# Will this change to a Trainium2 kernel pass its check?

The kernel runs 3 model parts in a row (amd135, samvit, qwen05) on the 8 cores of one Trainium2 chip. It is written with Tile and Bass and kept as a source tree under src/, which a build step joins into one file. The check builds it, runs it in the instruction-level simulator with the race detector on, and compares the outputs with a reference. The source before the change passes.

## The change

~~~diff
--- a/src/amd135/attention.py
+++ b/src/amd135/attention.py
@@ -59,12 +59,12 @@
         softmax.normalize(self.env, mix[:], self.o[j][:], st[:, 4:7], st[:, 8:11])
         flat = mix[:].rearrange("p h e -> p (h e)")
         self.talk.send(0, lambda r: [(SETS[r % 2][j], mixed[:, n * (r // 2) : n * (r // 2 + 1)], flat)], WIDE, last=j == 0)
-def run(env, l, window):
+def run(env, l, meanwhile):
     mixed = env.arena[f"a{l}.mixed"]
     with env.exchange.open([mixed], sems=1) as talk:
         t = Attention(env, l, talk)
         t.scores(0, 1)
-        env.stream.open(window, t.first)
+        meanwhile(t.first)
         t.low(0), t.low(1)
         t.scores(2)
         t.low(2)
--- a/src/amd135/ffn.py
+++ b/src/amd135/ffn.py
@@ -6,7 +6,7 @@
 from src.common.order import alternate
 from src.common.routes import WHOLE
 ORDER = ((OWN, 0), (OTHER, 0), (OTHER, 1), (OWN, 1))
-def run(env, l, xb):
+def run(env, l, xb, window):
     a, pre = env.arena, f"a{l}."
     hT, st = [a[f"{pre}h{i}T"] for i in range(2)], [a[f"{pre}fst{i}"] for i in range(2)]
     hidT = [a[f"{pre}hid{i}T"] for i in range(2)]
@@ -19,15 +19,17 @@
         ffn.share(talk, 1, st[OWN][:, 0:2], st[OTHER][:, 0:2])
         talk.wait(0, WHOLE, [hT[OTHER][:]])
         talk.wait(1, WHOLE, [st[OTHER][:]])
+        ps = {}
         for k, (who, g) in enumerate(ORDER):
-            ps = []
             for i, n in enumerate(("gate", "up")):
-                ps.append(a.banks(f"{pre}ps_{n}", 2 * ((k + 1) % 2) + i, [P, HALF], F32))
-                project(env, ps[i], hT[who], [env.stream.get(f"{pre}w_{n}{g}")])
+                ps[n] = a.banks(f"{pre}ps_{n}", 2 * ((k + 1) % 2) + i, [P, HALF], F32)
+                first = project(env, ps[n], hT[who], [env.stream.get(f"{pre}w_{n}{g}")])
+                if k == 1 and i == 0:
+                    env.stream.open(window, first)
                 if i == 0 and k:
                     _fold(env, pre, k - 1, hidT)
-            ffn.gated(env, ps[0][:], ps[1][:], a[f"{pre}silu{k % 2}"][:], a[f"{pre}hid{k % 2}"][:], st[who][:, 1:2])
-        env.stream.free(*(f"{pre}w_{n}{g}" for n in ("gate", "up") for g in range(GROUPS)))
+            ffn.gated(env, ps["gate"][:], ps["up"][:], a[f"{pre}silu{k % 2}"][:], a[f"{pre}hid{k % 2}"][:], st[who][:, 1:2])
+        env.stream.free(*(f"{pre}w_{n}{g}" for g in range(GROUPS) for n in ("gate", "up")))
         weights = [env.stream.get(f"{pre}w_down{g}") for g in range(GROUPS)]
         last = lambda: _fold(env, pre, len(ORDER) - 1, hidT)
         ffn.finish(env, talk, 2, pre[:-1], xb, hidT, weights, (6, 2), last)
--- a/src/amd135/loads.py
+++ b/src/amd135/loads.py
@@ -1,7 +1,7 @@
 from src.amd135.config import GROUPS, KEY
 from src.common.matmul import HALF
 from src.common.stream import matrix
-ATTENTION, MERGE = 43, 62
+START, ATTENTION, MERGE, HIDDEN = 14, 28, 7, 42
 def loads(env, l):
     w = lambda n: env.ins[f"{KEY}_w_{n}"][l]
     some = lambda n, ap: matrix(f"a{l}.w_{n}", ap)
--- a/src/amd135/merge.py
+++ b/src/amd135/merge.py
@@ -5,10 +5,10 @@
 def run(env, l, window):
     a, pre = env.arena, f"a{l}."
     mixT = a[pre + "mixT"]
-    transpose_halves(env, pre + "psM", (4, 5), a[pre + "mixed"], mixT, CHUNKS)
+    first = transpose_halves(env, pre + "psM", (4, 5), a[pre + "mixed"], mixT, CHUNKS)
+    env.stream.open(window, first)
     ps = a.banks(pre + "ps_o", 0, [P, D], F32)
-    first = project(env, ps, mixT, [env.stream.get(pre + "w_o")])
+    project(env, ps, mixT, [env.stream.get(pre + "w_o")])
     env.stream.free(pre + "w_o")
-    env.stream.open(window, first)
     env.residual.rounded(ps[:], a[pre + "xm"][:], env.dve)
 
--- a/src/amd135/qkv.py
+++ b/src/amd135/qkv.py
@@ -3,15 +3,15 @@
 from src.common.env import ACT, BF16, CORES, F32, P
 from src.common.matmul import project
 from src.common.routes import PAIR, QUAD
-def run(env, l, meanwhile=None):
+def run(env, l, window, meanwhile):
     a, pre = env.arena, f"a{l}."
     kT, v, qT = a[pre + "kT"], a[pre + "v"], a[pre + "qT"]
     xb, hT = a[pre + "xb"], a[pre + "hT"]
     with env.exchange.open([kT, v, qT], sems=3) as talk:
-        norm.rms_features(env, pre + "psT", xb, hT, lambda c: env.columns["a"].col("g_a", l * CHUNKS + c), (6, 7))
+        first = norm.rms_features(env, pre + "psT", xb, hT, lambda c: env.columns["a"].col("g_a", l * CHUNKS + c), (6, 7))
+        env.stream.open(window, first)
         env.residual.settle()
-        if meanwhile:
-            meanwhile(env)
+        meanwhile()
         scale = norm.rms_scale(env, xb[:], a[pre + "junk"][:], a[pre + "stats"], EPS)
         ps = {n: _project(env, l, n, hT, bank) for n, bank in (("q", 0), ("k", 2), ("v", 4))}
         for n in "qk":
--- a/src/common/ffn.py
+++ b/src/common/ffn.py
@@ -20,7 +20,7 @@
 def share(talk, sem, mine, theirs, last=False):
     talk.send(sem, lambda r: [(r ^ 1, theirs, mine)], WHOLE, last=last)
 def down(env, pre, hidT, weights, bank):
-    out = env.arena.banks(f"{pre}.ps_down", bank, [P, weights[0].shape[1] * weights[0].shape[3]], F32)
+    out = env.arena.banks(f"{pre}.ps_down", bank, [P, weights[0].shape[2]], F32)
     project(env, out, hidT, weights)
     return out
 def finish(env, talk, sem, pre, xb, hidT, weights, banks, last):
--- a/src/common/matmul.py
+++ b/src/common/matmul.py
@@ -5,14 +5,7 @@
 def column_groups(width):
     return [(c, min(c + HALF, width)) for c in range(0, width, HALF)]
 def project(env, ps, hT, weights):
-    n, first = weights[0].shape[3], None
-    for lo, hi in column_groups(weights[0].shape[1] * n):
-        pairs, c = [], 0
-        for w in weights:
-            for k in range(w.shape[2]):
-                pairs.append((hT[:, c, :], w[:, lo // n : hi // n, k, :]))
-                c += 1
-        m = accumulate(env, ps[:, lo:hi], pairs)
-        first = first or m
-    return first
+    chunks = [(w, k) for w in weights for k in range(w.shape[1])]
+    cols = column_groups(weights[0].shape[2])
+    return [accumulate(env, ps[:, lo:hi], [(hT[:, c, :], w[:, k, lo:hi]) for c, (w, k) in enumerate(chunks)]) for lo, hi in cols][0]
 
--- a/src/common/norm.py
+++ b/src/common/norm.py
@@ -2,7 +2,7 @@
 from src.common.root import inverse_root
 from src.common.transpose import transpose_affine
 def rms_features(env, name, xb, hT, gain, banks):
-    transpose_affine(env, name, banks, xb, hT, gain, None, xb.shape[1] // 128)
+    return transpose_affine(env, name, banks, xb, hT, gain, None, xb.shape[1] // 128)
 def rms_scale(env, xb, junk, stats, eps):
     env.act.activation(junk, xb, ACT.Square, scale=xb.shape[1] ** -0.5, accum_out=stats[:, 0:1])
     inverse_root(env, stats[:, 1:2], stats[:, 0:1], eps)
@@ -17,6 +17,6 @@
     env.dve.bn_aggr(out=st[:, 0:2], in_=st[:, 2:14])
     inverse_root(env, st[:, 14:15], st[:, 1:2], eps)
     env.dve.tensor_scalar(out=xn[:], in0=x[:], scalar1=st[:, 0:1], scalar2=st[:, 14:15], op0=ALU.subtract, op1=ALU.mult)
-    transpose_affine(env, f"{pre}.psT", banks, xn, hT, gain, bias, d // 128)
-    return hT
+    first = transpose_affine(env, f"{pre}.psT", banks, xn, hT, gain, bias, d // 128)
+    return hT, first
 
--- a/src/common/rows.py
+++ b/src/common/rows.py
@@ -2,7 +2,7 @@
     c = 0
     for tile, ap in vectors:
         n = tile.shape[1]
-        env.sp.dma_start(out=row[:, c : c + n], in_=ap.unsqueeze(0))
+        env.pool.dma_start(out=row[:, c : c + n], in_=ap.unsqueeze(0))
         c += n
 def repeat(env, row, tiles):
     c = 0
--- a/src/common/stream.py
+++ b/src/common/stream.py
@@ -4,11 +4,6 @@
 from src.common.order import after
 DEPTH = 8
 LANDED = 16
-BLOCK = 256
-def matrix(name, w, n=BLOCK):
-    blocks, chunks = w.shape[1] // n, w.shape[0] // P
-    source = [((slice(None), b), w[:, b * n : (b + 1) * n].rearrange("(c p) n -> p c n", p=P)) for b in range(blocks)]
-    return Load(name, (P, blocks, chunks, n), source)
 @dataclass(frozen=True)
 class Load:
     name: str
@@ -21,6 +16,8 @@
         for d in self.shape[1:]:
             n *= d
         return -(-n // 32) * 32
+def matrix(name, w):
+    return Load(name, (P, w.shape[0] // P, w.shape[1]), w.rearrange("(c p) n -> p c n", p=P))
 class Stream:
     def __init__(self, env, base, size):
         self.env, self.base, self.size = env, base, size
--- a/src/common/transpose.py
+++ b/src/common/transpose.py
@@ -2,23 +2,25 @@
 from src.common.order import copy_on
 def blocks_to_psum(env, name, bank, src, blocks):
     ps = env.arena.banks(name, bank, [P, len(blocks), P], BF16)
-    for i, c in enumerate(blocks):
-        env.pe.transpose(ps[:, i, :], src[:, c * P : (c + 1) * P], env.consts.ident[:])
-    return ps
+    return ps, [env.pe.transpose(ps[:, i, :], src[:, c * P : (c + 1) * P], env.consts.ident[:]) for i, c in enumerate(blocks)][0]
 def transpose_plain(env, name, bank, src, dst, n, engine):
-    ps = blocks_to_psum(env, name, bank, src, range(n))
+    ps, _ = blocks_to_psum(env, name, bank, src, range(n))
     copy_on(env, engine, dst, ps[:])
 def transpose_halves(env, name, banks, src, dst, n):
+    firsts = []
     for bank, engine, blocks in zip(banks, ("act", "dve"), (range(n // 2), range(n // 2, n))):
-        ps = blocks_to_psum(env, name, bank, src, blocks)
+        ps, first = blocks_to_psum(env, name, bank, src, blocks)
         copy_on(env, engine, dst[:, blocks.start : blocks.stop, :], ps[:])
+        firsts.append(first)
+    return firsts[0]
 def transpose_affine(env, name, banks, src, dst, gain, bias, n):
     halves = (range(n // 2), range(n // 2, n))
-    ps = [blocks_to_psum(env, name, bank, src, blocks) for bank, blocks in zip(banks, halves)]
+    ps, firsts = zip(*(blocks_to_psum(env, name, bank, src, blocks) for bank, blocks in zip(banks, halves)))
     for i in range(n // 2):
         c = halves[0][i]
         env.act.activation(dst[:, c, :], ps[0][:, i, :], ACT.Identity, scale=gain(c), bias=bias(c) if bias else 0.0)
         c = halves[1][i]
         op1 = dict(scalar2=bias(c), op1=ALU.add) if bias else dict(scalar2=None)
         env.dve.tensor_scalar(out=dst[:, c, :], in0=ps[1][:, i, :], scalar1=gain(c), op0=ALU.mult, **op1)
+    return firsts[0]
 
--- a/src/qwen05/inputs.py
+++ b/src/qwen05/inputs.py
@@ -2,7 +2,7 @@
 from src.common.root import inverse_root
 from src.common.routes import PAIR
 from src.qwen05.config import CHUNKS, D, EPS, MINE, OLD, SEQS
-def run(env):
+def run(env, meanwhile):
     a = env.arena
     xs, x2, y = a["q.xs"], a["q.x2"], a["s.y"]
     ps = a.banks("q.psX", 0, [P, OLD // P, SEQS], F32)
@@ -12,6 +12,7 @@
         env.dve.tensor_copy(out=xs[:, :, : CHUNKS - 1, :], in_=ps[:].rearrange("p c (r b) -> p r c b", b=MINE))
         env.dve.tensor_copy(out=xs[:, :, CHUNKS - 1, :], in_=ps[:, 0, :].rearrange("p (r b) -> p r b", b=MINE))
         talk.send(0, lambda r: [(to, x2[:], xs[:, to]) for to in range(CORES)] if r == 0 else [])
+        meanwhile()
         talk.wait(0, PAIR, [x2[:]])
     env.dve.tensor_copy(out=a["q.x2f"][:], in_=x2[:])
 def scales(env, x, sq, tokens, st):
--- a/src/qwen05/plan.py
+++ b/src/qwen05/plan.py
@@ -11,7 +11,7 @@
         b("kraw", (P, MINE, KV, BLOCKS * E), BF16, CACHED, "s.qkv"),
         b("v", (P, MINE, KV, BLOCKS * E), BF16, CACHED, "q.attn"),
         b("kT", (P, MINE, PAST), BF16, "s.qkv", "q.attn"),
-        b("wq", (P, CHUNKS, G, KV * E), BF16, "s.ffn", "q.qkv"),
+        b("wq", (P, CHUNKS, G, KV * E), BF16, "q.in", "q.qkv"),
         b("pick", (P, SEQS), BF16, LOADED, "q.in"),
         b("turn", (P, P), BF16, LOADED, "q.qkv"),
         b("mine", (P, MINE), F32, LOADED, "q.attn"),
--- a/src/qwen05/setup.py
+++ b/src/qwen05/setup.py
@@ -1,7 +1,7 @@
 from src.common.columns import Columns, vector_rows
 from src.common.env import ALU, BF16, P
 from src.common.order import alternate, copy_on
-from src.qwen05.config import BLOCKS, E, KEY, KV, MINE, SEQS
+from src.qwen05.config import BLOCKS, CHUNKS, E, KEY, KV, MINE, SEQS
 def inputs(env):
     a, pool, ins = env.arena, env.pool, env.ins
     named = lambda n: ins[f"{KEY}_{n}"]
@@ -9,7 +9,7 @@
     vectors.append(("b_qk", named("b_q").rearrange("(k g e) -> g k e", k=KV, e=E)))
     vectors.append(("b_k", vector_rows(named("b_k"))))
     vectors += [(n, named(n).partition_broadcast(4).rearrange("r a e -> a r e")) for n in ("cos", "sin")]
-    env.columns["q"] = Columns(env, "q", vectors, env.sp)
+    env.columns["q"] = Columns(env, "q", vectors, env.pool)
     pick, turn, mine = a["q.pick"], a["q.turn"], a["q.mine"]
     pool.memset(pick[:], 0.0)
     pool.affine_select(out=pick[:], in_=pick[:], compare_op=ALU.not_equal, fill=1.0, base=-1, pattern=[[-2, SEQS]], channel_multiplier=1)
@@ -25,12 +25,14 @@
         pool.memset(mine[64 * b : 64 * b + 64, b : b + 1], 1.0)
     pool.memset(a["q.qT"][:], 0.0)
     pool.memset(a["q.parts"][:], 0.0)
-    env.sp.dma_start(out=a["q.b_v"][:], in_=env.ins[f"{KEY}_b_v"].partition_broadcast(MINE))
-def pair_heads(env, c):
-    src = env.stream.get("q.w_q")[:, c, :].rearrange("p (k g e) -> p k g e", k=KV, e=E)
-    dst = env.arena["q.wq"][:, c].rearrange("p g (k e) -> p k g e", k=KV)
-    for k in range(KV):
-        env.dve.tensor_copy(out=dst[:, k], in_=src[:, k])
+    env.pool.dma_start(out=a["q.b_v"][:], in_=env.ins[f"{KEY}_b_v"].partition_broadcast(MINE))
+def pair_heads(env):
+    for c in range(CHUNKS):
+        src = env.stream.get("q.w_q")[:, c, :].rearrange("p (k g e) -> p k g e", k=KV, e=E)
+        dst = env.arena["q.wq"][:, c].rearrange("p g (k e) -> p k g e", k=KV)
+        for k in range(KV):
+            env.dve.tensor_copy(out=dst[:, k], in_=src[:, k])
+    env.stream.free("q.w_q")
 def turn_cache(env):
     a = env.arena
     raw, kT = env.stream.get("q.kraw"), a["q.kT"]
--- a/src/samvit/attention.py
+++ b/src/samvit/attention.py
@@ -42,11 +42,11 @@
         for i in range(2):
             h = 2 * p + i
             accumulate(self.env, self.o[:, h, :], [(pT[:, 2 * i + b, :], self.v[b][:, h * E : (h + 1) * E]) for b in range(2)])
-def run(env, window):
+def run(env, meanwhile):
     st, mixed = env.arena["s.ast"], env.arena["s.mixed"]
     t = Attention(env)
     t.scores(0)
-    env.stream.open(window, t.first)
+    meanwhile(t.first)
     t.scores(1)
     t.low(0)
     t.probs(0)
--- a/src/samvit/ffn.py
+++ b/src/samvit/ffn.py
@@ -6,7 +6,7 @@
 from src.common.routes import WHOLE
 from src.samvit.config import EPS, GROUPS
 ORDER = ((OWN, 0), (OWN, 1), (OTHER, 0), (OTHER, 1), (OTHER, 2), (OWN, 2))
-def run(env, xb, meanwhile):
+def run(env, xb, window):
     a = env.arena
     col = lambda n: lambda c: env.columns["s"].col(n, c)
     hT, hidT = [a["s.n2.hT"], a["s.other.hT"]], [a[f"s.hid{i}T"] for i in range(2)]
@@ -18,12 +18,13 @@
         talk.wait(0, WHOLE, [hT[OTHER][:]])
         for k, (who, g) in enumerate(ORDER):
             ps = a.banks("s.ps_up", k % 4, [P, HALF], F32)
-            project(env, ps, hT[who], [env.stream.get(f"s.w_up{g}")])
+            first = project(env, ps, hT[who], [env.stream.get(f"s.w_up{g}")])
+            if (who, g) == (OTHER, 0):
+                env.stream.open(window, first)
             bias = a["s.b_up"][:, g * HALF : (g + 1) * HALF]
             ffn.biased_gelu(env, ps[:], bias, a[f"s.pre{k % 2}"][:], a[f"s.hid{k % 2}"][:])
             if k:
                 _fold(env, k - 1, hidT)
-            meanwhile(k)
         env.stream.free(*(f"s.w_up{g}" for g in range(GROUPS)))
         weights = [env.stream.get(f"s.w_down{g}") for g in range(GROUPS)]
         ffn.finish(env, talk, 1, "s", xb, hidT, weights, (6, 2), lambda: _fold(env, len(ORDER) - 1, hidT))
--- a/src/samvit/loads.py
+++ b/src/samvit/loads.py
@@ -3,7 +3,7 @@
 from src.common.matmul import HALF
 from src.common.stream import Load, matrix
 from src.samvit.config import GROUPS, HEADS, KEY, RANGE
-ATTENTION, MERGE = 41, 62
+START, ATTENTION, MERGE, HIDDEN = 14, 22, 7, 44
 def loads(env):
     w = lambda n: env.ins[f"{KEY}_w_{n}"]
     some = lambda n, ap: matrix(f"s.w_{n}", ap)
@@ -15,6 +15,6 @@
     table, out = env.ins[f"{KEY}_pos_bias"], []
     for i, n in enumerate(("before", "near", "after")):
         ap = bass.AP(tensor=table.tensor, offset=RANGE + P * (i - 1) - (P - 1), ap=[[1, P], [table.shape[1], HEADS], [1, P]])
-        out.append(Load(f"s.{n}", (P, HEADS, P), ap, home=f"s.{n}"))
+        out.append((f"s.{n}", ap))
     return out
 
--- a/src/samvit/merge.py
+++ b/src/samvit/merge.py
@@ -5,10 +5,10 @@
 def run(env, window):
     a = env.arena
     mixT = a["s.mixT"]
-    transpose_halves(env, "s.psM", (4, 5), a["s.mixed"], mixT, CHUNKS)
+    first = transpose_halves(env, "s.psM", (4, 5), a["s.mixed"], mixT, CHUNKS)
+    env.stream.open(window, first)
     ps = a.banks("s.ps_o", 0, [P, D], F32)
-    first = project(env, ps, mixT, [env.stream.get("s.w_o")])
+    project(env, ps, mixT, [env.stream.get("s.w_o")])
     env.stream.free("s.w_o")
-    env.stream.open(window, first)
     env.residual.add(ps[:])
 
--- a/src/samvit/plan.py
+++ b/src/samvit/plan.py
@@ -3,7 +3,7 @@
 from src.common.env import BF16, CORES, F32, P
 from src.samvit.config import CHUNKS, D, FH, HEADS
 STAGES = ["s.qkv", "s.attn", "s.merge", "s.ffn"]
-LOADED, TURNED = "a0.ffn", "a1.qkv"
+LOADED, TURNED = "a0.attn", "a1.qkv"
 def buffers():
     b = lambda n, shape, dtype, first, last=None: Buf("s." + n, shape, dtype, first, last or first)
     qkv, attn, merge, ffn = STAGES
@@ -12,7 +12,7 @@
         b("b_rows", (1, 5 * D + FH), BF16, LOADED),
         *(b(f"b_{n}", (P, D), BF16, LOADED, last) for n, last in (("q", qkv), ("k", qkv), ("v", qkv), ("o", merge), ("down", ffn))),
         b("b_up", (P, FH), BF16, LOADED, ffn),
-        *(b(n, (P, HEADS, P), BF16, "a0.merge", TURNED) for n in ("before", "near", "after")),
+        *(b(n, (P, HEADS, P), BF16, "setup", TURNED) for n in ("before", "near", "after")),
         b("flips", (P, 3, P), BF16, LOADED, TURNED),
         b("bias", (P, HEADS, 2, P), BF16, TURNED, attn),
         b("y", (P, D), BF16, ffn, "q.out"),
--- a/src/samvit/qkv.py
+++ b/src/samvit/qkv.py
@@ -4,13 +4,14 @@
 from src.common.routes import WHOLE
 from src.common.transpose import transpose_plain
 from src.samvit.config import CHUNKS, D, EPS
-def run(env, xb, meanwhile):
+def run(env, xb, window, meanwhile):
     a, x = env.arena, env.arena["x"]
     col = lambda n: lambda c: env.columns["s"].col(n, c)
     kT, v = (a["s.kT0"], a["s.kT1"]), (a["s.v0"], a["s.v1"])
     env.columns["s"].turn(5)
     with env.exchange.open([kT[1], v[1]], sems=2) as talk:
-        hT = norm.ln_features(env, "s.n1", xb, col("g_a"), col("b_a"), EPS, (6, 7))
+        hT, first = norm.ln_features(env, "s.n1", xb, col("g_a"), col("b_a"), EPS, (6, 7))
+        env.stream.open(window, first)
         env.residual.restart(xb[:])
         env.residual.settle()
         ps = {n: _project(env, n, hT, bank) for n, bank in (("k", 0), ("v", 2))}
--- a/src/samvit/setup.py
+++ b/src/samvit/setup.py
@@ -3,10 +3,14 @@
 from src.common.env import ALU, F32, P
 from src.common.matmul import accumulate
 from src.common.order import alternate, copy_on
+from src.samvit import loads
 from src.samvit.config import HEADS, KEY, SCALE
+def tables(env):
+    for name, ap in loads.tables(env):
+        env.pool.dma_start(out=env.arena[name][:], in_=ap)
 def inputs(env):
     names = ("g_a", "b_a", "g_m", "b_m")
-    env.columns["s"] = Columns(env, "s", [(n, vector_rows(env.ins[f"{KEY}_{n}"])) for n in names], env.sp)
+    env.columns["s"] = Columns(env, "s", [(n, vector_rows(env.ins[f"{KEY}_{n}"])) for n in names], env.pool)
     rows.load(env, env.arena["s.b_rows"], [(env.arena[f"s.b_{n}"], env.ins[f"{KEY}_b_{n}"]) for n in ("k", "v", "q", "o", "up", "down")])
     flips = env.arena["s.flips"]
     env.pool.memset(flips[:], 0.0)
@@ -21,7 +25,7 @@
     rows.repeat(env, env.arena["s.b_rows"], [env.arena[f"s.b_{n}"] for n in ("k", "v", "q", "o", "up", "down")])
 def position_bias(env):
     a = env.arena
-    flips, tables = a["s.flips"], [env.stream.get(f"s.{n}") for n in ("before", "near", "after")]
+    flips, tables = a["s.flips"], [a[f"s.{n}"] for n in ("before", "near", "after")]
     for g in range(0, HEADS, 4):
         heads = slice(g, g + 4)
         for k, terms in enumerate((((1, 0),), ((0, 1), (2, 2)))):
--- a/src/schedule.py
+++ b/src/schedule.py
@@ -40,7 +40,7 @@
     first, second = (amd_loads.loads(env, l) for l in range(LAYERS))
     k_cache, v_cache = qwen_loads.cache(env)
     sam, qwen = sam_loads.loads(env), qwen_loads.loads(env)
-    env.stream.add([*first, *sam_loads.tables(env), *second[:8], k_cache, *second[8:], v_cache, *sam[:7], qwen[0], *sam[7:], *qwen[1:]])
+    env.stream.add([*first, *second, *sam[:2], k_cache, *sam[2:], *qwen[:3], v_cache, *qwen[3:]])
 def run(env):
     a = env.arena
     env.sp.dma_start(out=a["a0.xb"][:], in_=env.ins["amd135_x"])
@@ -53,25 +53,41 @@
     amd_setup.tables(env)
     env.residual = Residual(env, a["x"])
     env.residual.restart(a["a0.xb"][:])
-    for l, out in enumerate((a["a1.xb"], a["a.y"])):
-        amd_qkv.run(env, l, sam_setup.repeat_rows if l else amd_setup.masks)
-        if l:
-            sam_setup.position_bias(env)
-        amd_attention.run(env, l, amd_loads.ATTENTION)
-        amd_merge.run(env, l, amd_loads.MERGE)
-        if not l:
-            sam_setup.inputs(env)
-        else:
-            qwen_setup.inputs(env)
-        amd_ffn.run(env, l, out)
-    sam_qkv.run(env, a["a.y"], lambda: qwen_setup.turn_cache(env))
-    sam_attention.run(env, sam_loads.ATTENTION)
+    amd_layer(env, 0, a["a1.xb"], first_extras)
+    amd_layer(env, 1, a["a.y"], second_extras)
+    sam_layer(env)
+    qwen_layer(env)
+def first_extras(env, stage):
+    if stage == "sends":
+        sam_setup.tables(env)
+        amd_setup.masks(env)
+    elif stage == "attention":
+        sam_setup.inputs(env)
+def second_extras(env, stage):
+    if stage == "arrivals":
+        sam_setup.position_bias(env)
+    elif stage == "attention":
+        sam_setup.repeat_rows(env)
+        qwen_setup.inputs(env)
+def amd_layer(env, l, out, extras):
+    def attending(first):
+        env.stream.open(amd_loads.ATTENTION, first)
+        extras(env, "attention")
+    amd_qkv.run(env, l, amd_loads.START if l else 0, lambda: extras(env, "sends"))
+    extras(env, "arrivals")
+    amd_attention.run(env, l, attending)
+    amd_merge.run(env, l, amd_loads.MERGE)
+    amd_ffn.run(env, l, out, amd_loads.HIDDEN)
+def sam_layer(env):
+    a = env.arena
+    sam_qkv.run(env, a["a.y"], sam_loads.START, lambda: qwen_setup.turn_cache(env))
+    sam_attention.run(env, lambda first: env.stream.open(sam_loads.ATTENTION, first))
     handover.rows_to_root(env, a["a.y"], a["a.yall"], env.outs[0])
     sam_merge.run(env, sam_loads.MERGE)
-    sam_ffn.run(env, a["s.y"], lambda k: qwen_setup.pair_heads(env, k))
-    qwen_setup.pair_heads(env, 6)
-    env.stream.free("q.w_q")
-    qwen_inputs.run(env)
+    sam_ffn.run(env, a["s.y"], sam_loads.HIDDEN)
+def qwen_layer(env):
+    a = env.arena
+    qwen_inputs.run(env, lambda: qwen_setup.pair_heads(env))
     env.stream.open(100)
     handover.rows_to_root(env, a["s.y"], a["s.yall"], env.outs[1])
     qwen_qkv.run(env)
~~~

## Review

The diff removes the blocked matrix layout in src/common/stream.py, opens the merge windows ahead of the projection, adds windows in the qkv and ffn stages and drops the three position tables from the stream. From src/common/stream.py: how are loads placed in memory, on which queue do they run, and what do open, get and free wait for?

~~~text
$ cat -n src/common/stream.py | sed -n '1,80p'
1	from collections import deque
2	from dataclasses import dataclass
3	from src.common.env import BF16, P
4	from src.common.order import after
5	DEPTH = 8
6	LANDED = 16
7	BLOCK = 256
8	def matrix(name, w, n=BLOCK):
9	    blocks, chunks = w.shape[1] // n, w.shape[0] // P
10	    source = [((slice(None), b), w[:, b * n : (b + 1) * n].rearrange("(c p) n -> p c n", p=P)) for b in range(blocks)]
11	    return Load(name, (P, blocks, chunks, n), source)
12	@dataclass(frozen=True)
13	class Load:
14	    name: str
15	    shape: tuple
16	    source: object
17	    home: str = None
18	    @property
19	    def bytes(self):
20	        n = 2
21	        for d in self.shape[1:]:
22	            n *= d
23	        return -(-n // 32) * 32
24	class Stream:
25	    def __init__(self, env, base, size):
26	        self.env, self.base, self.size = env, base, size
27	        self.sems = [env.tc.alloc_semaphore(f"load{i}") for i in range(DEPTH)]
28	        self.waiting = deque()
29	        self.held = deque()
30	        self.released = set()
31	        self.tiles = {}
32	        self.head = self.count = 0
33	    def add(self, loads):
34	        self.waiting.extend(loads)
35	    def _fits(self, n):
36	        if not self.held:
37	            return 0
38	        tail, head = self.held[0][1], self.head
39	        if head > tail:
40	            if head + n <= self.size:
41	                return head
42	            return 0 if n <= tail else None
43	        return head if head + n <= tail else None
44	    def open(self, budget, gate=None):
45	        left = budget * 1024
46	        while self.waiting and self.waiting[0].bytes <= left:
47	            load = self.waiting[0]
48	            if load.home:
49	                tile = self.env.arena[load.home]
50	            else:
51	                start = self._fits(load.bytes)
52	                if start is None:
53	                    break
54	                tile = self.env.arena.at(load.name, load.shape, BF16, self.base + start)
55	                self.head = start + load.bytes
56	                self.held.append((load.name, start, self.head))
57	            self.waiting.popleft()
58	            self._start(load, tile, gate)
59	            self.tiles[load.name] = tile
60	            left -= load.bytes
61	    def _start(self, load, tile, gate):
62	        env, sem = self.env, self.sems[self.count % DEPTH]
63	        self.count += 1
64	        pieces = load.source if isinstance(load.source, list) else [(slice(None), load.source)]
65	        with env.tc.tile_critical(name=f"load{self.count}", done={(sem, LANDED * len(pieces)): [tile[:]]}):
66	            if gate is not None:
67	                after(env, env.tc.active_crit_inst, gate, "the stream is closed until here")
68	            for part, source in pieces:
69	                env.sp.dma_start(out=tile[part], in_=source).then_inc(sem, LANDED)
70	    def get(self, name):
71	        assert name in self.tiles, f"{name} is not loaded yet: the ring holds {[h[0] for h in self.held]}, next {self.waiting[0].name}"
72	        return self.tiles[name]
73	    def free(self, *names):
74	        self.released.update(names)
75	        while self.held and self.held[0][0] in self.released:
76	            self.held.popleft()
~~~

Lines 5 and 35-76 answer it: a window stops when its budget, the ring space or the list of loads ends, loads start on env.sp, after the gate where one is given, get asserts presence and returns the tile, and eight semaphores rotate. From the schedule.py hunk: in what order do stages, loads and windows stand before the change, and where are base and size of the ring set?

~~~text
$ cat -n src/schedule.py | sed -n '1,80p'
1	from src.amd135 import attention as amd_attention
2	from src.amd135 import ffn as amd_ffn
3	from src.amd135 import loads as amd_loads
4	from src.amd135 import merge as amd_merge
5	from src.amd135 import plan as amd_plan
6	from src.amd135 import qkv as amd_qkv
7	from src.amd135 import setup as amd_setup
8	from src.amd135.config import D, LAYERS
9	from src.common import consts, handover, root
10	from src.common.arena import Arena, Buf
11	from src.common.env import ENG, F32, P
12	from src.common.exchange import Exchange
13	from src.common.residual import Residual
14	from src.common.stream import Stream
15	from src.qwen05 import attention as qwen_attention
16	from src.qwen05 import ffn as qwen_ffn
17	from src.qwen05 import inputs as qwen_inputs
18	from src.qwen05 import loads as qwen_loads
19	from src.qwen05 import merge as qwen_merge
20	from src.qwen05 import output as qwen_output
21	from src.qwen05 import plan as qwen_plan
22	from src.qwen05 import qkv as qwen_qkv
23	from src.qwen05 import setup as qwen_setup
24	from src.samvit import attention as sam_attention
25	from src.samvit import ffn as sam_ffn
26	from src.samvit import loads as sam_loads
27	from src.samvit import merge as sam_merge
28	from src.samvit import plan as sam_plan
29	from src.samvit import qkv as sam_qkv
30	from src.samvit import setup as sam_setup
31	STAGES = ["setup", *amd_plan.STAGES, *sam_plan.STAGES, *qwen_plan.STAGES]
32	LIMIT = 206 * 1024
33	BY_HAND = {ENG.PE, ENG.Activation, ENG.DVE, ENG.SP, ENG.Pool}
34	def prepare(env, sbuf, psum):
35	    bufs = [Buf("x", (P, D), F32, "setup", "s.ffn"), *consts.buffers(STAGES[-1]), *root.buffers("setup", STAGES[-1])]
36	    bufs += [*amd_plan.buffers(), *sam_plan.buffers(), *qwen_plan.buffers()]
37	    env.arena = a = Arena(sbuf, psum, bufs, STAGES, LIMIT)
38	    env.stream = Stream(env, a.top, LIMIT - a.top)
39	    env.exchange = Exchange(env)
40	    first, second = (amd_loads.loads(env, l) for l in range(LAYERS))
41	    k_cache, v_cache = qwen_loads.cache(env)
42	    sam, qwen = sam_loads.loads(env), qwen_loads.loads(env)
43	    env.stream.add([*first, *sam_loads.tables(env), *second[:8], k_cache, *second[8:], v_cache, *sam[:7], qwen[0], *sam[7:], *qwen[1:]])
44	def run(env):
45	    a = env.arena
46	    env.sp.dma_start(out=a["a0.xb"][:], in_=env.ins["amd135_x"])
47	    amd_setup.inputs(env)
48	    env.consts = consts.Consts(env)
49	    env.stream.open(28)
50	    env.rank_on_sp = env.sp.partition_id()
51	    env.consts.parity(env)
52	    env.columns["a"].turn(5)
53	    amd_setup.tables(env)
54	    env.residual = Residual(env, a["x"])
55	    env.residual.restart(a["a0.xb"][:])
56	    for l, out in enumerate((a["a1.xb"], a["a.y"])):
57	        amd_qkv.run(env, l, sam_setup.repeat_rows if l else amd_setup.masks)
58	        if l:
59	            sam_setup.position_bias(env)
60	        amd_attention.run(env, l, amd_loads.ATTENTION)
61	        amd_merge.run(env, l, amd_loads.MERGE)
62	        if not l:
63	            sam_setup.inputs(env)
64	        else:
65	            qwen_setup.inputs(env)
66	        amd_ffn.run(env, l, out)
67	    sam_qkv.run(env, a["a.y"], lambda: qwen_setup.turn_cache(env))
68	    sam_attention.run(env, sam_loads.ATTENTION)
69	    handover.rows_to_root(env, a["a.y"], a["a.yall"], env.outs[0])
70	    sam_merge.run(env, sam_loads.MERGE)
71	    sam_ffn.run(env, a["s.y"], lambda k: qwen_setup.pair_heads(env, k))
72	    qwen_setup.pair_heads(env, 6)
73	    env.stream.free("q.w_q")
74	    qwen_inputs.run(env)
75	    env.stream.open(100)
76	    handover.rows_to_root(env, a["s.y"], a["s.yall"], env.outs[1])
77	    qwen_qkv.run(env)
78	    qwen_attention.run(env)
79	    qwen_merge.run(env)
80	    qwen_ffn.run(env)
~~~

Lines 37-43 set the ring from a.top to LIMIT, and line 57 runs repeat_rows in the qkv stage of layer 1; the diff moves it to the attention stage of that layer, after position_bias. The import on line 10 names src/common/arena.py: how are planned buffers placed, and what happens when a tile is used outside its stages?

~~~text
$ cat -n src/common/arena.py | sed -n '1,70p'
1	from dataclasses import dataclass
2	from src.common.env import BANK, BF16
3	ALIGN = 32
4	SLACK = 1
5	@dataclass(frozen=True)
6	class Buf:
7	    name: str
8	    shape: tuple
9	    dtype: object
10	    first: str
11	    last: str
12	    @property
13	    def bytes(self):
14	        n = 2 if self.dtype == BF16 else 4
15	        for d in self.shape[1:]:
16	            n *= d
17	        return -(-n // ALIGN) * ALIGN
18	def place(bufs, stages):
19	    at = {s: i for i, s in enumerate(stages)}
20	    done, offsets = [], {}
21	    for b in sorted(bufs, key=lambda b: -b.bytes):
22	        lo, hi = at[b.first], at[b.last] + SLACK
23	        assert lo <= hi, b
24	        alive = sorted((offsets[o.name], o.bytes) for o in done if at[o.first] <= hi and lo <= at[o.last] + SLACK)
25	        start = 0
26	        for o, size in alive:
27	            if start + b.bytes <= o:
28	                break
29	            start = max(start, o + size)
30	        assert b.name not in offsets, b.name
31	        offsets[b.name] = start
32	        done.append(b)
33	    return offsets, max(offsets[b.name] + b.bytes for b in bufs)
34	class Arena:
35	    def __init__(self, sbuf, psum, bufs, stages, limit):
36	        self.sbuf, self.psum = sbuf, psum
37	        self.bufs = {b.name: b for b in bufs}
38	        self.offsets, self.top = place(bufs, stages)
39	        self.limit = limit
40	        self.tiles = {}
41	        self.count = 0
42	    def __getitem__(self, name):
43	        if name not in self.tiles:
44	            b = self.bufs[name]
45	            self.tiles[name] = self.sbuf.tile(list(b.shape), b.dtype, name=name.replace(".", "_"), offset=self.offsets[name])
46	        return self.tiles[name]
47	    def at(self, name, shape, dtype, offset):
48	        assert offset >= self.top, (name, offset, self.top)
49	        return self.sbuf.tile(list(shape), dtype, name=name.replace(".", "_"), offset=offset)
50	    def banks(self, name, first, shape, dtype):
51	        self.count += 1
52	        return self.psum.tile(list(shape), dtype, name=f"{name.replace('.', '_')}_{self.count}", offset=first * BANK)
~~~

Lines 4 and 17-33 answer it: place reuses bytes by declared stages plus SLACK of one, and __getitem__ lines 42-46 checks no stage. So the moved repeat_rows decides one hazard. From the samvit/setup.py hunk: which tiles do inputs and repeat_rows touch, on which engines, and when is b_rows last read?

~~~text
$ cat -n src/samvit/setup.py | sed -n '1,50p'
1	from src.common import rows
2	from src.common.columns import Columns, vector_rows
3	from src.common.env import ALU, F32, P
4	from src.common.matmul import accumulate
5	from src.common.order import alternate, copy_on
6	from src.samvit.config import HEADS, KEY, SCALE
7	def inputs(env):
8	    names = ("g_a", "b_a", "g_m", "b_m")
9	    env.columns["s"] = Columns(env, "s", [(n, vector_rows(env.ins[f"{KEY}_{n}"])) for n in names], env.sp)
10	    rows.load(env, env.arena["s.b_rows"], [(env.arena[f"s.b_{n}"], env.ins[f"{KEY}_b_{n}"]) for n in ("k", "v", "q", "o", "up", "down")])
11	    flips = env.arena["s.flips"]
12	    env.pool.memset(flips[:], 0.0)
13	    env.pool.affine_select(
14	        out=flips[:, 0], in_=flips[:, 0], compare_op=ALU.not_equal, fill=1 / SCALE, base=1 - P, pattern=[[1, P]], channel_multiplier=1
15	    )
16	    for i in range(2):
17	        env.pool.tensor_scalar(
18	            out=flips[:, 1 + i], in0=flips[:, 0], scalar1=env.consts.odd[:, i : i + 1], scalar2=1 / P, op0=ALU.mult, op1=ALU.mult
19	        )
20	def repeat_rows(env):
21	    rows.repeat(env, env.arena["s.b_rows"], [env.arena[f"s.b_{n}"] for n in ("k", "v", "q", "o", "up", "down")])
22	def position_bias(env):
23	    a = env.arena
24	    flips, tables = a["s.flips"], [env.stream.get(f"s.{n}") for n in ("before", "near", "after")]
25	    for g in range(0, HEADS, 4):
26	        heads = slice(g, g + 4)
27	        for k, terms in enumerate((((1, 0),), ((0, 1), (2, 2)))):
28	            ps = a.banks("s.psB", k, [P, 4, P], F32)
29	            accumulate(env, ps[:], [(flips[:, i], tables[t][:, heads]) for t, i in terms])
30	            copy_on(env, alternate(k, "act", "dve"), a["s.bias"][:, heads, k, :], ps[:])
~~~

The samvit/plan.py hunk changes LOADED and the first stage of the three tables: which lifetimes and sizes does the whole list now declare, for b_rows and its neighbours?

~~~text
$ cat -n src/samvit/plan.py | sed -n '1,60p'
1	from src.common import columns
2	from src.common.arena import Buf
3	from src.common.env import BF16, CORES, F32, P
4	from src.samvit.config import CHUNKS, D, FH, HEADS
5	STAGES = ["s.qkv", "s.attn", "s.merge", "s.ffn"]
6	LOADED, TURNED = "a0.ffn", "a1.qkv"
7	def buffers():
8	    b = lambda n, shape, dtype, first, last=None: Buf("s." + n, shape, dtype, first, last or first)
9	    qkv, attn, merge, ffn = STAGES
10	    return [
11	        *columns.buffers("s", LOADED, TURNED, ffn),
12	        b("b_rows", (1, 5 * D + FH), BF16, LOADED),
13	        *(b(f"b_{n}", (P, D), BF16, LOADED, last) for n, last in (("q", qkv), ("k", qkv), ("v", qkv), ("o", merge), ("down", ffn))),
14	        b("b_up", (P, FH), BF16, LOADED, ffn),
15	        *(b(n, (P, HEADS, P), BF16, "a0.merge", TURNED) for n in ("before", "near", "after")),
16	        b("flips", (P, 3, P), BF16, LOADED, TURNED),
17	        b("bias", (P, HEADS, 2, P), BF16, TURNED, attn),
18	        b("y", (P, D), BF16, ffn, "q.out"),
19	        b("yall", (P, CORES, D), BF16, ffn, "q.out"),
20	        b("mixed", (P, D), BF16, attn, merge),
21	        b("mixT", (P, CHUNKS, P), BF16, merge),
22	        b("ast", (P, 64), F32, attn),
23	        b("qT", (P, CHUNKS, P), BF16, qkv, attn),
24	        *(b(f"{n}.sb", (P, D), BF16, qkv) for n in "qk"),
25	        *(b(f"kT{i}", (P, CHUNKS, P), BF16, qkv, attn) for i in range(2)),
26	        *(b(f"v{i}", (P, D), BF16, qkv, attn) for i in range(2)),
27	        *(b(f"low{i}", (P, 2, 256), F32, attn) for i in range(2)),
28	        *(b(f"probs{i}", (P, 2, 256), BF16, attn) for i in range(2)),
29	        *(b(f"pT{i}", (P, 4, P), BF16, attn) for i in range(2)),
30	        *(x for n, s in (("n1", qkv), ("n2", ffn)) for x in (b(n + ".xn", (P, D), BF16, s), b(n + ".hT", (P, CHUNKS, P), BF16, s), b(n + ".stats", (P, 16), F32, s))),
31	        b("other.hT", (P, CHUNKS, P), BF16, ffn),
32	        *(b(f"hid{i}T", (P, FH // P, P), BF16, ffn) for i in range(2)),
33	        *(b(f"pre{i}", (P, 512), F32, ffn) for i in range(2)),
34	        *(b(f"hid{i}", (P, 512), BF16, ffn) for i in range(2)),
35	        b("there", (P, D), F32, ffn),
36	        b("back", (P, D), F32, ffn),
37	    ]
~~~

The diff's file src/common/rows.py loads and repeats the row: in what way is the row read by repeat, and by which engine?

~~~text
$ cat -n src/common/rows.py | sed -n '1,20p'
1	def load(env, row, vectors):
2	    c = 0
3	    for tile, ap in vectors:
4	        n = tile.shape[1]
5	        env.sp.dma_start(out=row[:, c : c + n], in_=ap.unsqueeze(0))
6	        c += n
7	def repeat(env, row, tiles):
8	    c = 0
9	    for tile in tiles:
10	        n = tile.shape[1]
11	        env.pool.partition_broadcast(tile[:], row[:, c : c + n])
12	        c += n
~~~

The lines answer it: b_rows has first and last LOADED, so the new a0.attn plus SLACK reserves it to a0.merge, while repeat on env.pool, rows.py line 11, now reads it in layer 1's attention. schedule.py line 31 takes amd_plan.STAGES: which buffers of src/amd135/plan.py begin at a0.ffn, a1.qkv or a1.attn?

~~~text
$ cat -n src/amd135/plan.py | sed -n '1,60p'
1	from src.amd135.config import CHUNKS, D, FH, LAYERS, MINE
2	from src.common import columns
3	from src.common.arena import Buf
4	from src.common.env import BF16, CORES, F32, P
5	STAGES = [f"a{l}.{s}" for l in range(LAYERS) for s in ("qkv", "attn", "merge", "ffn")]
6	def buffers():
7	    out = [
8	        *columns.buffers("a", "setup", "setup", "a1.ffn"),
9	        Buf("a.cos", (P, 64), BF16, "setup", "a1.qkv"),
10	        Buf("a.sin", (P, 64), BF16, "setup", "a1.qkv"),
11	        *(Buf(f"a.{n}0", (P, 32), BF16, "setup", "setup") for n in ("cos", "sin")),
12	        Buf("a.gap", (P, 256), F32, "setup", "setup"),
13	        Buf("a.mask", (P, 2, 1024), BF16, "setup", "a1.attn"),
14	        Buf("a.y", (P, D), BF16, "a1.ffn", "s.attn"),
15	        Buf("a.yall", (P, CORES, D), BF16, "a1.ffn", "s.attn"),
16	    ]
17	    for l in range(LAYERS):
18	        a, qkv, attn, merge, ffn = f"a{l}.", f"a{l}.qkv", f"a{l}.attn", f"a{l}.merge", f"a{l}.ffn"
19	        b = lambda n, shape, dtype, first, last=None: Buf(a + n, shape, dtype, first, last or first)
20	        before = f"a{l - 1}.ffn" if l else "setup"
21	        out += [
22	            b("xb", (P, D), BF16, before, qkv),
23	            b("hT", (P, CHUNKS, P), BF16, qkv),
24	            b("junk", (P, D), BF16, qkv, ffn),
25	            b("stats", (P, 16), F32, qkv),
26	            *(b(f"{v}.{t}", (P, D), BF16, qkv) for v in "kq" for t in ("sb", "t1", "t2", "rot")),
27	            b("v.sb", (P, D), BF16, qkv, attn),
28	            b("kTs", (P, 4, 2, P), BF16, qkv, attn),
29	            b("qTs", (P, 4, 2, P), BF16, qkv, attn),
30	            b("kT", (P, CORES, 2, P), BF16, qkv, attn),
31	            b("qT", (P, 4, 2, P), BF16, qkv, attn),
32	            b("v", (P, CORES, MINE * 64), BF16, qkv, attn),
33	            b("ast", (P, 64), F32, attn),
34	            *(b(f"low{i}", (P, 1024), F32, attn) for i in range(3)),
35	            *(b(f"probs{i}", (P, 1024), BF16, attn) for i in range(2)),
36	            *(b(f"pT{i}", (P, 8, P), BF16, attn) for i in range(2)),
37	            *(b(f"mix{j}", (P, MINE, 64), BF16, attn, merge) for j in range(4)),
38	            b("mixed", (P, D), BF16, attn, merge),
39	            b("mixT", (P, CHUNKS, P), BF16, merge),
40	            b("xm", (P, D), BF16, merge, ffn),
41	            *(b(f"h{i}T", (P, CHUNKS, P), BF16, ffn) for i in range(2)),
42	            *(b(f"fst{i}", (P, 16), F32, ffn) for i in range(2)),
43	            *(b(f"hid{i}T", (P, FH // P, P), BF16, ffn) for i in range(2)),
44	            *(b(f"silu{i}", (P, 512), BF16, ffn) for i in range(2)),
45	            *(b(f"hid{i}", (P, 512), BF16, ffn) for i in range(2)),
46	            b("there", (P, D), F32, ffn),
47	            b("back", (P, D), F32, ffn, f"a{l + 1}.qkv" if l + 1 < LAYERS else "s.qkv"),
48	        ]
49	    return out
~~~

plan.py lines 41-47 begin twelve a0.ffn tiles, hid0T and hid1T among them, and lines 23-38 begin layer 1's at a1.qkv or a1.attn; b_rows is reserved to a0.merge. Following Buf and the config imports: which sizes do D, FH, MINE and HEADS give, and which other planned buffers lie beside these?

~~~text
$ grep -rnE '^([A-Z_]+, )*(D|FH|MINE|LAYERS|CHUNKS|GROUPS|HEADS|P|CORES|OLD|KV|G|E|SEQS|PAST|BLOCKS)(, [A-Z_0-9]+)* = |Buf\((f?"[^a]|n|name|pre|f"\{)|^(LOADED|CACHED)' src
src/qwen05/config.py:2:D, CHUNKS = 896, 7
src/qwen05/config.py:3:OLD = 768
src/qwen05/config.py:4:SEQS, MINE = 16, 2
src/qwen05/config.py:5:KV, G, E = 2, 7, 64
src/qwen05/config.py:6:PAST, BLOCKS = 2048, 16
src/qwen05/plan.py:5:LOADED, CACHED = "a1.qkv", "a1.merge"
src/qwen05/plan.py:8:    b = lambda n, shape, dtype, first, last=None: Buf("q." + n, shape, dtype, first, last or first)
src/samvit/config.py:2:D, CHUNKS = 768, 6
src/samvit/config.py:3:HEADS, E = 12, 64
src/samvit/config.py:4:FH = 1536
src/samvit/config.py:5:GROUPS = FH // 512
src/samvit/plan.py:6:LOADED, TURNED = "a0.ffn", "a1.qkv"
src/samvit/plan.py:8:    b = lambda n, shape, dtype, first, last=None: Buf("s." + n, shape, dtype, first, last or first)
src/schedule.py:35:    bufs = [Buf("x", (P, D), F32, "setup", "s.ffn"), *consts.buffers(STAGES[-1]), *root.buffers("setup", STAGES[-1])]
src/common/root.py:8:    return [Buf(f"c.root{i}", (P, WIDTH), F32, first, last) for i in range(4)]
src/common/consts.py:6:    b = lambda n, shape, dtype, end=last: Buf("c." + n, shape, dtype, "setup", end)
src/common/columns.py:4:    return [Buf(f"{pre}.rows", (P, P), BF16, loaded, turned), Buf(f"{pre}.cols", (P, P), F32, turned, last)]
src/common/env.py:7:CORES = 8
src/common/env.py:8:P = 128
src/amd135/config.py:2:LAYERS = 2
src/amd135/config.py:3:D, CHUNKS = 768, 6
src/amd135/config.py:4:HEADS, E = 12, 64
src/amd135/config.py:5:FH = 1024
src/amd135/config.py:6:GROUPS = FH // 512
src/amd135/config.py:9:MINE = 3
src/build.py:155:LOADED = {}
~~~

The sizes give b_rows 2*(5*768+1536)=10752 bytes, placed at 0 in stages 2-3, and a1.kT, 8*2*128*2=4096 bytes from stage 5, likely also near 0. arena.py lines 45-51 pass offset to sbuf.tile. What does Tile do with a new tile over an older one that is read later?

~~~text
$ grep -rnE '[Oo]verlap.*(tile|slot|alloc|releas)|(tile|slot|alloc|releas).*overlap|released (tile|slot)|(use|read|access).*after.*releas|[Dd]eadlock' lib/concourse
(library or docs, not printed)
~~~

lib/concourse/tile_scheduler.py lines 119-146 show that the scheduler raises a deadlock, with text on slot waits where there is any, but not when a slot is given up. From that term and the Buf offsets: do the docs say when a tile with a fixed offset takes bytes of another, and whether a later read of the older one holds it?

~~~text
$ grep -rnE '[Ss]lot|offset=|last (use|read|access)|another tile|same bytes|releas' docs
(library or docs, not printed)
~~~

docs/SKILL.md line 167 only points on for pool.tile with an offset; those lines did not show how its bytes change owner. The offset in src/common/arena.py line 45 leads on to that rule in the docs: does the new tile wait for the older one, and is a later access to the older one an error?

~~~text
$ grep -rnE 'offset=[A-Za-z0-9].*(tile|pool)|tile\(.*offset|tiles? .*(overlap|share).*(wait|free|dead|order)|tile.*(stale|no longer|older|earlier tile)|DeadlockException' docs/SKILL.md
(library or docs, not printed)
~~~

Line 167 of docs/SKILL.md again named the option without the rule, so the question stays open. tile_scheduler.py line 145 puts slot waits, where there are any, into the exception text; from that term and arena.py's offset: do the library's messages make a tile over another's bytes wait for its release, or refuse a late access to the old one?

~~~text
$ grep -rnE 'slot_wait|(old|older|previous|earlier|released|evicted|stale|another|dead) tile('"'"'s)?\b.*(read|access|wait|use|overlap|byte|offset)|(read|access|wait|use)[a-z]* .*(released|evicted|stale|dead|older|earlier) tile|tile.*offset=.*(wait|overlap|releas|order)' lib/concourse
(library or docs, not printed)
~~~

The last result showed slot waits in tile_scheduler.py lines 127-145 but no rule for a late reader, so that question stays open. Open too are the ring's fit, the s.rows lifetime and the qwen buffers. Does the check stop on b_rows, which is reserved to a0.merge but now read at a1.attn, as a wait of slots?

## Verdict

1. LOADED becomes a0.attn. samvit/plan.py line 12 gives b_rows that stage as first and last; arena.py line 22 adds one stage, so its 2*(5*768+1536)=10752 bytes are reserved to a0.merge.
2. Before, LOADED was a0.ffn and repeat_rows ran in a1.qkv (schedule.py line 57), exactly the stage that SLACK covers. Now second_extras runs it at a1.attn, three stages past a0.merge.
3. Tiles that begin at a0.ffn or a1.qkv may take these bytes. By size order b_rows likely lies at 0, a1.kT (4096 bytes) likely at 0 too, and a0.there or hid0T and hid1T likely inside the range. The qwen buffers were not read, so exact offsets stay open.
4. rows.py line 11 reads b_rows on env.pool. arena.py lines 42-46 check no stage. A new tile likely waits for the release of b_rows, hence for that late read, which likely stands behind work needing the a0.ffn or a1.qkv tiles: a cycle of slot waits. tile_scheduler.py lines 119-146 report such a stop. The release rule was not read; a bad read is the alternative.
5. Open, weighed lower: ring budgets and the assertion in stream.py line 71; semaphore counts of one piece per load; s.rows, declared to TURNED though turned in samvit/qkv.py; the Pool queue for the row loads; wq from q.in.

Forecast: deadlock.

## The check

~~~text
tile_stack_amd135_samvit_qwen05.py: 46 modules, 1498 lines
E   concourse.bass_interp.DeadlockException: Deadlock detected!
E   Tile a0_hid0T_2027 (needed by I-2376, InstTensorCopy from src/common/order.py:9) is waiting for a slot of tag 'offset=7168 bytes=2048 bufs=1 align_bytes=32' of pool 'arena' (bufs=1); live tiles on the bytes of that tag's free slots: s_b_rows_1112.
E   If tiles on the same bytes must be live at the same time, give one of them other bytes, for example with offset= or a larger ring window.
Core 0 deadlocked waiting for tile slot a0_hid0T_2027 (space=SB, bytes=262144, tag=Some("offset=7168 bytes=2048 bufs=1 align_bytes=32_arena_95")) in I-2376
(cores stuck: [0]; every core's waits and its program are in check.log)
1 failed
~~~

## Finding the cause

The check answers it: a0_hid0T at offset 7168 waits for its slot while s_b_rows, from offset 0, is live on those bytes. From the message's I-2376: what else does check.log say of s_b_rows, and which instructions hold or await it?

~~~text
$ grep -rnE 's_b_rows|I-2376|PartitionBroadcast' check.log
2:Core 0, ins I-2386, InstActivation from src/common/ffn.py:12 deadlocked waiting for instruction I-2376, InstTensorCopy from src/common/order.py:9 to start in instruction I-2386
138:Core 0, ins I-2716, InstMatmult from src/common/matmul.py:4 deadlocked waiting for instruction I-2376, InstTensorCopy from src/common/order.py:9 to complete in instruction I-2716
140:Core 0, ins I-2717, InstMatmult from src/common/matmul.py:4 deadlocked waiting for instruction I-2376, InstTensorCopy from src/common/order.py:9 to complete in instruction I-2717
142:Core 0, ins I-2718, InstMatmult from src/common/matmul.py:4 deadlocked waiting for instruction I-2376, InstTensorCopy from src/common/order.py:9 to complete in instruction I-2718
144:Core 0, ins I-2719, InstMatmult from src/common/matmul.py:4 deadlocked waiting for instruction I-2376, InstTensorCopy from src/common/order.py:9 to complete in instruction I-2719
154:Core 0, ins I-2724, InstMatmult from src/common/matmul.py:4 deadlocked waiting for instruction I-2376, InstTensorCopy from src/common/order.py:9 to complete in instruction I-2724
156:Core 0, ins I-2725, InstMatmult from src/common/matmul.py:4 deadlocked waiting for instruction I-2376, InstTensorCopy from src/common/order.py:9 to complete in instruction I-2725
159:Core 0, ins I-2726, InstMatmult from src/common/matmul.py:4 deadlocked waiting for instruction I-2376, InstTensorCopy from src/common/order.py:9 to complete in instruction I-2726
162:Core 0, ins I-2727, InstMatmult from src/common/matmul.py:4 deadlocked waiting for instruction I-2376, InstTensorCopy from src/common/order.py:9 to complete in instruction I-2727
1771:Core 0, ins I-3702, InstPartitionBroadcast from src/common/rows.py:11 deadlocked waiting for instruction I-3674, InstRegisterAlu from src/common/exchange.py:58 to start in instruction I-3702
1772:Core 0, ins I-3703, InstPartitionBroadcast from src/common/rows.py:11 deadlocked waiting for instruction I-3702, InstPartitionBroadcast from src/common/rows.py:11 to start in instruction I-3703
1773:Core 0, ins I-3704, InstPartitionBroadcast from src/common/rows.py:11 deadlocked waiting for instruction I-3703, InstPartitionBroadcast from src/common/rows.py:11 to start in instruction I-3704
1774:Core 0, ins I-3705, InstPartitionBroadcast from src/common/rows.py:11 deadlocked waiting for instruction I-3704, InstPartitionBroadcast from src/common/rows.py:11 to start in instruction I-3705
1775:Core 0, ins I-3706, InstPartitionBroadcast from src/common/rows.py:11 deadlocked waiting for instruction I-3705, InstPartitionBroadcast from src/common/rows.py:11 to start in instruction I-3706
1776:Core 0, ins I-3707, InstPartitionBroadcast from src/common/rows.py:11 deadlocked waiting for instruction I-3706, InstPartitionBroadcast from src/common/rows.py:11 to start in instruction I-3707
[cut]
~~~

Check.log shows it: the broadcasts I-3702 to I-3707 stand behind I-3674 of exchange.py:58, while I-2376 heads other engines' work. The likely cure is a longer reservation of b_rows, so arena.top could grow. From the diff's qwen05/plan.py hunk: which qwen buffers are live with b_rows, and could they move?

~~~text
$ cat -n src/qwen05/plan.py | sed -n '1,50p'
1	from src.common import columns
2	from src.common.arena import Buf
3	from src.common.env import BF16, CORES, F32, P
4	from src.qwen05.config import BLOCKS, CHUNKS, E, FC, G, KV, MINE, PAST, SEQS
5	LOADED, CACHED = "a1.qkv", "a1.merge"
6	STAGES = ["q.in", "q.qkv", "q.attn", "q.merge", "q.ffn", "q.out"]
7	def buffers():
8	    b = lambda n, shape, dtype, first, last=None: Buf("q." + n, shape, dtype, first, last or first)
9	    return [
10	        *columns.buffers("q", LOADED, "s.qkv", "q.out"),
11	        b("kraw", (P, MINE, KV, BLOCKS * E), BF16, CACHED, "s.qkv"),
12	        b("v", (P, MINE, KV, BLOCKS * E), BF16, CACHED, "q.attn"),
13	        b("kT", (P, MINE, PAST), BF16, "s.qkv", "q.attn"),
14	        b("wq", (P, CHUNKS, G, KV * E), BF16, "q.in", "q.qkv"),
15	        b("pick", (P, SEQS), BF16, LOADED, "q.in"),
16	        b("turn", (P, P), BF16, LOADED, "q.qkv"),
17	        b("mine", (P, MINE), F32, LOADED, "q.attn"),
18	        b("b_v", (MINE, P), BF16, LOADED, "q.qkv"),
19	        b("xs", (P, CORES, CHUNKS, MINE), BF16, "q.in", "q.qkv"),
20	        b("x2", (P, CHUNKS, MINE), BF16, "q.in", "q.merge"),
21	        b("x2f", (P, CHUNKS, MINE), F32, "q.in", "q.ffn"),
22	        b("sq", (P, CORES, CHUNKS, MINE), F32, "q.in", "q.ffn"),
23	        b("st", (P, 64), F32, "q.in", "q.out"),
24	        b("hT", (P, CHUNKS, MINE), BF16, "q.in", "q.qkv"),
25	        b("qk", (P, G + 1, MINE), F32, "q.qkv"),
26	        b("qkb", (P, G + 1, MINE), BF16, "q.qkv"),
27	        b("qkt", (P, G + 1, MINE), F32, "q.qkv"),
28	        b("qT", (P, MINE, 32), BF16, LOADED, "q.attn"),
29	        b("kn", (P, MINE), BF16, "q.qkv", "q.attn"),
30	        b("vn", (MINE, P), BF16, "q.qkv", "q.attn"),
31	        b("probs", (P, PAST), BF16, "q.attn"),
32	        b("pn", (P, MINE), BF16, "q.attn"),
33	        b("pnT", (MINE, P), BF16, "q.attn"),
34	        b("pT", (P, BLOCKS, MINE * KV, G), BF16, "q.attn"),
35	        b("mixT", (P, MINE, G), BF16, "q.attn", "q.merge"),
36	        b("xall", (P, CORES, CHUNKS, MINE), F32, "q.merge", "q.out"),
37	        b("hf", (P, CORES, CHUNKS, MINE), F32, "q.ffn"),
38	        b("hallT", (P, CHUNKS, SEQS), BF16, "q.ffn"),
39	        b("silu", (P, FC, SEQS), BF16, "q.ffn"),
40	        b("hidT", (P, FC, SEQS), BF16, "q.ffn"),
41	        b("part", (P, CHUNKS, SEQS), F32, "q.ffn", "q.out"),
42	        b("parts", (P, CORES, CHUNKS * SEQS), F32, LOADED, "q.out"),
43	        b("sum", (P, CHUNKS, SEQS), F32, "q.out"),
44	        b("yT", (P, CHUNKS, SEQS), BF16, "q.out"),
45	        b("y", (SEQS, CHUNKS, P), BF16, "q.out"),
46	    ]
~~~

Lines 11-42 answer it: kraw and v begin at a1.merge, kT at s.qkv and parts at a1.qkv, so moves are possible. The columns lines printed before declare s.rows to TURNED, which SLACK stretches to a1.attn, while samvit/qkv.py turns columns later. From src/common/columns.py: when does turn read rows?

~~~text
$ cat -n src/common/columns.py | sed -n '1,40p'
1	from src.common.arena import Buf
2	from src.common.env import BF16, F32, P
3	def buffers(pre, loaded, turned, last):
4	    return [Buf(f"{pre}.rows", (P, P), BF16, loaded, turned), Buf(f"{pre}.cols", (P, P), F32, turned, last)]
5	def vector_rows(ap):
6	    return ap.flatten().rearrange("(r p) -> r p", p=P)
7	class Columns:
8	    def __init__(self, env, pre, vectors, queue):
9	        self.env, self.pre = env, pre
10	        self.first, self.n = {}, 0
11	        self.rows = env.arena[f"{pre}.rows"]
12	        for name, ap in vectors:
13	            self.first[name] = self.n
14	            queue.dma_start(out=self.rows[self.n : self.n + ap.shape[0]], in_=ap)
15	            self.n += ap.shape[0]
16	    def turn(self, bank):
17	        env, n = self.env, self.n
18	        ps = env.arena.banks(f"{self.pre}.psC", bank, [P, P], BF16)
19	        env.pe.transpose(ps[:, :n], self.rows[:n, :], env.consts.ident[:n, :n])
20	        self.cols = env.arena[f"{self.pre}.cols"]
21	        env.dve.tensor_copy(out=self.cols[:, :n], in_=ps[:, :n])
22	    def col(self, name, i):
23	        c = self.first[name] + i
24	        return self.cols[:, c : c + 1]
25	    def some(self, name, n):
26	        c = self.first[name]
27	        return self.cols[:, c : c + n]
~~~

columns.py lines 16-21 answer it: turn reads rows on env.pe when called, and lines 3-4 leave s.rows declared only to TURNED; the check's slot message names s_b_rows alone as a live tile. With b_rows declared to the stage of its reader, does the build still find tiles waiting for a slot, and does the ring still hold each load?

The message names a0_hid0T at offset 7168, whose bytes the live s_b_rows still holds. samvit/plan.py line 12 gives b_rows LOADED as its first and last stage. The change set LOADED to a0.attn, so arena.py line 22 reserves its 10752 bytes to a0.merge, and place puts a0.hid0T over them at a0.ffn. The change also moved repeat_rows into second_extras, in the attention of layer 1, so rows.py line 11 reads b_rows there. I-2376, the copy into hid0T, waits for that slot; the broadcasts I-3702 to I-3707 stand on Pool behind I-3674 of exchange.py:58, likely held by work that needs I-2376. The two likely wait on each other. Before, LOADED was a0.ffn and the reader ran in a1.qkv, inside SLACK.

~~~diff
--- a/src/samvit/plan.py
+++ b/src/samvit/plan.py
@@ -9,7 +9,7 @@
     qkv, attn, merge, ffn = STAGES
     return [
         *columns.buffers("s", LOADED, TURNED, ffn),
-        b("b_rows", (1, 5 * D + FH), BF16, LOADED),
+        b("b_rows", (1, 5 * D + FH), BF16, LOADED, "a1.attn"),
         *(b(f"b_{n}", (P, D), BF16, LOADED, last) for n, last in (("q", qkv), ("k", qkv), ("v", qkv), ("o", merge), ("down", ffn))),
         b("b_up", (P, FH), BF16, LOADED, ffn),
         *(b(n, (P, HEADS, P), BF16, "setup", TURNED) for n in ("before", "near", "after")),
~~~

The slot cycle on b_rows likely goes, because no tile that begins between a0.attn and a1.merge can then take its bytes. The arena likely grows and the ring shrinks by some kilobytes, and the windows likely still fit. The kernel likely passes; the short reservation of s.rows is the risk left.

~~~text
tile_stack_amd135_samvit_qwen05.py: 46 modules, 1498 lines
Relative error of output 0 in the simulator: 6.338e-03
Relative error of output 1 in the simulator: 7.984e-03
Relative error of output 2 in the simulator: 8.566e-03
1 passed
~~~

## Why

The change set LOADED to a0.attn in src/samvit/plan.py and moved repeat_rows into layer 1's attention. b_rows, with LOADED as first and last stage, was then reserved through a0.merge (one SLACK stage in arena.py), and a0_hid0T, starting at a0.ffn, got offset 7168 on its bytes. At the build, I-2376, the copy into a0_hid0T, waited for the slot while s_b_rows was live; the first broadcast, I-3702, waited for I-3674 of exchange.py:58 to start. The links from I-3674 back to I-2376 were not printed. Declaring b_rows to a1.attn alone made the check pass; no run separated the new LOADED from the moved reader.

For b_rows, both passing versions had a reservation, SLACK included, that reached the stage of repeat_rows; the failing one ended before it.

Read before the verdict: src/common/stream.py:1-80, src/schedule.py:1-80, src/common/arena.py:1-70, src/samvit/setup.py:1-50, src/samvit/plan.py:1-60, src/common/rows.py:1-20, src/amd135/plan.py:1-60.
